# Will this change to a Trainium2 kernel pass its check?

The kernel runs 3 model parts in a row (whispe, codegen350, persimmon) on the 8 cores of one Trainium2 chip. It is written with Tile and Bass and kept as a source tree under src/, which a build step joins into one file. The check builds it, runs it in the instruction-level simulator with the race detector on, and compares the outputs with a reference. The source before the change passes.

## The change

~~~diff
--- a/src/common/consts.py
+++ b/src/common/consts.py
@@ -1,7 +1,7 @@
 from src.common.plan import EARLY, LATE
 from src.common.types import ALU, AX
 NEG = -(2.0 ** 100)
-SEMS = ("c_pool", "c_ld0", "c_ld1", "c_ld2", "c_cols", "c_vec", "c_sel")
+SEMS = ("c_pool", "c_ld0", "c_ld1", "c_ld2", "c_cols", "c_vec")
 IDENT, FILLED, SHAPED = 2, 12, 19
 def _row(k, queue, dst, name, sem):
     queue.dma_start(dst, k.ins[name].rearrange("(o n) -> o n", o=1)).then_inc(k.s[sem], 16)
@@ -62,5 +62,5 @@
 def dve_sel(k):
     k.dve.wait_ge(k.s["c_pool"], FILLED + 1)
     with k.nc.allow_low_precision("sums of one 1 and zeros"):
-        k.dve.tensor_reduce(k.t["sel"][:, 80:96], k.t["seltmp"][:], AX.X, ALU.add).then_inc(k.s["c_sel"], 1)
+        k.dve.tensor_reduce(k.t["sel"][:, 80:96], k.t["seltmp"][:], AX.X, ALU.add)
 
--- a/src/schedule/start1.py
+++ b/src/schedule/start1.py
@@ -17,14 +17,14 @@
     n1.dve_moments(k, 0)
     n1.dve_moments(k, 1)
     n1.dve_scale(k, 0)
+    n1.dve_moments(k, 2)
     consts.dve_columns(k)
+    n1.dve_moments(k, 3)
+    n1.lift(k, 1)
     fold.dve(k)
-    n1.lift(k, 1)
-    for m in (2, 3):
-        n1.dve_moments(k, m)
     n1.dve_moments(k, 4)
+    n1.lift(k, 3)
     n1.dve_moments(k, 5)
-    n1.lift(k, 3)
     n1.dve_scale(k, 5)
     q1.dve_values(k, 0)
     n1.lift(k, 5)
@@ -36,9 +36,9 @@
     consts.act_early(k)
     n1.act_scale(k, 1)
     n1.lift(k, 0)
-    fold.act(k)
     n1.act_scale(k, 2)
     n1.act_scale(k, 3)
+    fold.act(k)
     n1.lift(k, 2)
     n1.act_scale(k, 4)
     q1.act_evacuate(k, 0)
@@ -54,14 +54,15 @@
     consts.pe_columns(k)
     warm.pe(k, 3, 2)
     n1.pe_turn(k, 1)
-    warm.pe(k, 4, 2)
+    warm.pe(k, 2, 2)
     fold.pe(k)
+    n1.pe_turn(k, 2)
+    warm.pe(k, 2, 2)
+    n1.pe_turn(k, 3)
     q1.pe(k, 0)
-    n1.pe_turn(k, 2)
-    n1.pe_turn(k, 3)
+    n1.pe_turn(k, 4)
+    q1.pe(k, 1)
     q1.pe_values(k, 0)
-    q1.pe(k, 1)
-    n1.pe_turn(k, 4)
     n1.pe_turn(k, 5)
     q1.pe_values(k, 1)
     q1.pe(k, 2)
--- a/src/whispe/attention.py
+++ b/src/whispe/attention.py
@@ -56,10 +56,9 @@
             sm.act_exp(k, C, b, a)
             if b and a == 3:
                 sm.lift(k, C, 0)
-    sm.lift(k, C, 1)
-    sm.lift(k, C, 2)
+    for n in (1, 2, 3):
+        sm.lift(k, C, n)
     sm.act_rows(k, C, 2)
-    sm.lift(k, C, 3)
     for a in range(6):
         sm.act_exp(k, C, 2, a)
 def act_lift(k, n):
--- a/src/whispe/qkv.py
+++ b/src/whispe/qkv.py
@@ -1,5 +1,5 @@
 from src.common.types import ACT
-SEMS = ("q1_mm", "q1_ev", "q1_vv", "q1_pad")
+SEMS = ("q1_mm", "q1_vm", "q1_ev", "q1_vv", "q1_pad")
 def dve_pads(k):
     for h in (0, 1):
         pad = slice(64 - 64 * h, 128 - 64 * h)
@@ -31,18 +31,18 @@
         k.pe.matmul(out, k.t["ones"][0:1, :], k.t["vb1"][:], start=True, stop=False)
         for c in range(8):
             mm = k.pe.matmul(out, k.t["hT"][:, c, t0:t0 + 128], k.t["wf1"][:, 2, c], start=False, stop=c == 7)
-    mm.then_inc(k.s["q1_mm"], 1)
+    mm.then_inc(k.s["q1_vm"], 1)
 def act_evacuate(k, j):
     if j == 0:
         k.act.wait_ge(k.s["q1_fb"], 3)
     for i, n in enumerate("qk"):
-        k.act.wait_ge(k.s["q1_mm"], 3 * j + i + 1)
+        k.act.wait_ge(k.s["q1_mm"], 2 * j + i + 1)
         bank = k.bank[2 + 3 * (j % 2) + i]
         for h in (0, 1):
             r = slice(64 * h, 64 * h + 64)
             k.act.activation(k.t[f"{n}1{h}"][r, 256 * j:256 * j + 256], bank[r, 0:256], ACT.Identity, bias=k.t["qb1"][r, i:i + 1]).then_inc(k.s["q1_ev"], 1)
 def dve_values(k, j):
-    k.dve.wait_ge(k.s["q1_mm"], 3 * j + 3)
+    k.dve.wait_ge(k.s["q1_vm"], j + 1)
     src = k.bank[4 + 3 * (j % 2)][:, 0:256].rearrange("p (t h e) -> p t h e", t=2, h=2)
     k.dve.tensor_copy(k.t["v1"][:, 2 * j:2 * j + 2, :, 0:64], src).then_inc(k.s["q1_vv"], 1)
 
~~~

## Review

The diff splits the value matmul's semaphore off q1_mm into q1_vm, drops c_sel, and reorders calls in src/schedule/start1.py. From the hunk in src/whispe/qkv.py: which banks do q1.pe and q1.pe_values write, what does each wait for, and what counts do the readers expect?

~~~text
$ cat -n src/whispe/qkv.py | sed -n '1,60p'
1	from src.common.types import ACT
2	SEMS = ("q1_mm", "q1_ev", "q1_vv", "q1_pad")
3	def dve_pads(k):
4	    for h in (0, 1):
5	        pad = slice(64 - 64 * h, 128 - 64 * h)
6	        k.dve.memset(k.t[f"q1{h}"][pad], 0.0).then_inc(k.s["q1_pad"], 1)
7	        k.dve.memset(k.t[f"k1{h}"][pad], 1.0).then_inc(k.s["q1_pad"], 1)
8	    k.dve.memset(k.t["v1"][:, :, :, 64:65], 1.0).then_inc(k.s["q1_pad"], 1)
9	def pe(k, j):
10	    if j == 0:
11	        k.pe.wait_ge(k.s["c_vec"], 2)
12	    if j == 1:
13	        k.pe.wait_ge(k.s["q1_fb"], 3)
14	    if j == 2:
15	        k.pe.wait_ge(k.s["q1_ev"], 4)
16	        k.pe.wait_ge(k.s["q1_vv"], 1)
17	    k.pe.wait_ge(k.s["n1_la"], j + 1)
18	    k.pe.wait_ge(k.s["n1_ld"], j + 1)
19	    for i in (0, 1):
20	        for c in range(8):
21	            if j == 0 and i == 0:
22	                k.pe.wait_ge(k.s["q1_wf"], c + 1)
23	            out = k.bank[2 + 3 * (j % 2) + i][:, 0:256]
24	            mm = k.pe.matmul(out, k.t["wf1"][:, i, c], k.t["hT"][:, c, 256 * j:256 * j + 256], start=c == 0, stop=c == 7)
25	        mm.then_inc(k.s["q1_mm"], 1)
26	def pe_values(k, j):
27	    if j == 0:
28	        k.pe.wait_ge(k.s["q1_fb"], 3)
29	    for u in (0, 1):
30	        out, t0 = k.bank[4 + 3 * (j % 2)][:, 128 * u:128 * u + 128], 256 * j + 128 * u
31	        k.pe.matmul(out, k.t["ones"][0:1, :], k.t["vb1"][:], start=True, stop=False)
32	        for c in range(8):
33	            mm = k.pe.matmul(out, k.t["hT"][:, c, t0:t0 + 128], k.t["wf1"][:, 2, c], start=False, stop=c == 7)
34	    mm.then_inc(k.s["q1_mm"], 1)
35	def act_evacuate(k, j):
36	    if j == 0:
37	        k.act.wait_ge(k.s["q1_fb"], 3)
38	    for i, n in enumerate("qk"):
39	        k.act.wait_ge(k.s["q1_mm"], 3 * j + i + 1)
40	        bank = k.bank[2 + 3 * (j % 2) + i]
41	        for h in (0, 1):
42	            r = slice(64 * h, 64 * h + 64)
43	            k.act.activation(k.t[f"{n}1{h}"][r, 256 * j:256 * j + 256], bank[r, 0:256], ACT.Identity, bias=k.t["qb1"][r, i:i + 1]).then_inc(k.s["q1_ev"], 1)
44	def dve_values(k, j):
45	    k.dve.wait_ge(k.s["q1_mm"], 3 * j + 3)
46	    src = k.bank[4 + 3 * (j % 2)][:, 0:256].rearrange("p (t h e) -> p t h e", t=2, h=2)
47	    k.dve.tensor_copy(k.t["v1"][:, 2 * j:2 * j + 2, :, 0:64], src).then_inc(k.s["q1_vv"], 1)
~~~

The look answered: q1.pe writes banks 2, 3 or 5, 6, pe_values bank 4 or 7, q1.pe 1 and pe_values 0 wait q1_fb 3, and each q1.pe j waits j + 1 on n1_la and n1_ld. Hazards opened: a q1_mm wait elsewhere counting value increments; banks 5 to 7 still held by fold or n1 turns; a lift/turn cycle; readers of sel. From the start1.py hunk: what are the full engine orders before the change?

~~~text
$ cat -n src/schedule/start1.py | sed -n '1,80p'
1	from src.common import consts
2	from src.common import exchange
3	from src.common import warm
4	from src.whispe import attention as a1
5	from src.whispe import fold
6	from src.whispe import norm_in as n1
7	from src.whispe import qkv as q1
8	def pool(k):
9	    consts.pool_ident(k)
10	    consts.pool_fill(k)
11	    exchange.hello(k)
12	    for m in range(6):
13	        n1.pool_rstd(k, m)
14	    consts.pool_shape(k)
15	def dve(k):
16	    q1.dve_pads(k)
17	    n1.dve_moments(k, 0)
18	    n1.dve_moments(k, 1)
19	    n1.dve_scale(k, 0)
20	    consts.dve_columns(k)
21	    fold.dve(k)
22	    n1.lift(k, 1)
23	    for m in (2, 3):
24	        n1.dve_moments(k, m)
25	    n1.dve_moments(k, 4)
26	    n1.dve_moments(k, 5)
27	    n1.lift(k, 3)
28	    n1.dve_scale(k, 5)
29	    q1.dve_values(k, 0)
30	    n1.lift(k, 5)
31	    q1.dve_values(k, 1)
32	    consts.dve_sel(k)
33	    q1.dve_values(k, 2)
34	    a1.dve_blocks(k)
35	def act(k):
36	    consts.act_early(k)
37	    n1.act_scale(k, 1)
38	    n1.lift(k, 0)
39	    fold.act(k)
40	    n1.act_scale(k, 2)
41	    n1.act_scale(k, 3)
42	    n1.lift(k, 2)
43	    n1.act_scale(k, 4)
44	    q1.act_evacuate(k, 0)
45	    n1.lift(k, 4)
46	    q1.act_evacuate(k, 1)
47	    q1.act_evacuate(k, 2)
48	    a1.act_blocks(k)
49	def pe(k):
50	    k.pe.wait_ge(k.s["c_pool"], 12)
51	    warm.pe(k, 12, 2)
52	    n1.pe_turn(k, 0)
53	    warm.pe(k, 4, 2)
54	    consts.pe_columns(k)
55	    warm.pe(k, 3, 2)
56	    n1.pe_turn(k, 1)
57	    warm.pe(k, 4, 2)
58	    fold.pe(k)
59	    q1.pe(k, 0)
60	    n1.pe_turn(k, 2)
61	    n1.pe_turn(k, 3)
62	    q1.pe_values(k, 0)
63	    q1.pe(k, 1)
64	    n1.pe_turn(k, 4)
65	    n1.pe_turn(k, 5)
66	    q1.pe_values(k, 1)
67	    q1.pe(k, 2)
68	    q1.pe_values(k, 2)
69	    k.pe.wait_ge(k.s["q1_ev"], 12)
70	    k.pe.wait_ge(k.s["q1_pad"], 5)
71	    a1.pe_blocks(k)
~~~

The value matmul and the q/k matmuls shared q1_mm before the change, as src/whispe/qkv.py lines 25, 34, 39 and 45 showed. From those names: where else in src/ do q1_mm, q1_vv, q1_ev, q1_fb, c_sel, n1_la or n1_ld get waited for or incremented?

~~~text
$ grep -rnE 'q1_mm|q1_vv|q1_ev|q1_vm|q1_fb|c_sel|n1_la|n1_ld|"sel"|seltmp' src
src/common/consts.py:4:SEMS = ("c_pool", "c_ld0", "c_ld1", "c_ld2", "c_cols", "c_vec", "c_sel")
src/common/consts.py:47:    for name, value in (("half", -0.5), ("ones", 1.0), ("sel", 0.0), ("seltmp", 1.0), ("mask", 0.0), ("maskT", 0.0), ("spread", 1.0)):
src/common/consts.py:55:    k.pool.affine_select(t["seltmp"][:], t["seltmp"][:], [[1, 16], [16, 8]], ALU.is_equal, 0.0, base=0, channel_multiplier=-1).then_inc(s, 1)
src/common/consts.py:65:        k.dve.tensor_reduce(k.t["sel"][:, 80:96], k.t["seltmp"][:], AX.X, ALU.add).then_inc(k.s["c_sel"], 1)
src/common/plan.py:7:    "sel": Place(_C + 512, (128, 176), BF),
src/common/plan.py:8:    "seltmp": Place(_C + 896, (128, 16, 8), BF),
src/whispe/norm_in.py:3:SEMS = tuple(f"x{m}" for m in range(6)) + ("n1_st", "n1_ag", "n1_pw", "n1_nb", "n1_sd", "n1_sa", "n1_tp", "n1_la", "n1_ld")
src/whispe/norm_in.py:41:        engine.wait_ge(k.s["n1_ld"], LIFT_DVE.index(m) + 1)
src/whispe/norm_in.py:43:        engine.wait_ge(k.s["n1_la"], LIFT_ACT.index(m) + 1)
src/whispe/norm_in.py:60:        k.dve.tensor_copy(out, src).then_inc(k.s["n1_ld"], 1)
src/whispe/norm_in.py:63:        k.act.copy(out, src).then_inc(k.s["n1_la"], 1)
src/whispe/fold.py:3:SEMS = ("q1_wf", "q1_fs", "q1_fb")
src/whispe/fold.py:27:        k.act.activation(k.t["qb1"][:, i:i + 1], bank[:, i:i + 1], ACT.Identity, bias=vf[:, b:b + 1]).then_inc(k.s["q1_fb"], 1)
src/whispe/fold.py:28:    k.act.copy(k.t["vb1"][:], bank[0:1, 128:256]).then_inc(k.s["q1_fb"], 1)
src/whispe/finish.py:18:            sel = k.t["sel"][:, 80 - 16 * m:80 - 16 * m + OWN[g]]
src/whispe/qkv.py:2:SEMS = ("q1_mm", "q1_ev", "q1_vv", "q1_pad")
src/whispe/qkv.py:13:        k.pe.wait_ge(k.s["q1_fb"], 3)
src/whispe/qkv.py:15:        k.pe.wait_ge(k.s["q1_ev"], 4)
src/whispe/qkv.py:16:        k.pe.wait_ge(k.s["q1_vv"], 1)
src/whispe/qkv.py:17:    k.pe.wait_ge(k.s["n1_la"], j + 1)
src/whispe/qkv.py:18:    k.pe.wait_ge(k.s["n1_ld"], j + 1)
src/whispe/qkv.py:25:        mm.then_inc(k.s["q1_mm"], 1)
src/whispe/qkv.py:28:        k.pe.wait_ge(k.s["q1_fb"], 3)
src/whispe/qkv.py:34:    mm.then_inc(k.s["q1_mm"], 1)
src/whispe/qkv.py:37:        k.act.wait_ge(k.s["q1_fb"], 3)
src/whispe/qkv.py:39:        k.act.wait_ge(k.s["q1_mm"], 3 * j + i + 1)
src/whispe/qkv.py:43:            k.act.activation(k.t[f"{n}1{h}"][r, 256 * j:256 * j + 256], bank[r, 0:256], ACT.Identity, bias=k.t["qb1"][r, i:i + 1]).then_inc(k.s["q1_ev"], 1)
src/whispe/qkv.py:45:    k.dve.wait_ge(k.s["q1_mm"], 3 * j + 3)
src/whispe/qkv.py:47:    k.dve.tensor_copy(k.t["v1"][:, 2 * j:2 * j + 2, :, 0:64], src).then_inc(k.s["q1_vv"], 1)
src/persimmon/config.py:7:    (_UP[2:3], "attn1", "mlp3", (("q1_wf", 8), ("q1_fb", 3), ("q2_mm", 3))),
src/persimmon/finish.py:16:            sel = k.t["sel"][:, 80 - 16 * m:112 - 16 * m]
src/schedule/start1.py:69:    k.pe.wait_ge(k.s["q1_ev"], 12)
src/codegen350/finish.py:16:            sel = k.t["sel"][:, 80 - 16 * u:112 - 16 * u]
~~~

c_sel has no literal wait in that grep; q1_mm is waited literally at qkv.py lines 39 and 45, and norm_in.py holds the n1 counts by LIFT_DVE and LIFT_ACT order. Whether fold's and n1's banks overlap stays open. From norm_in.py: what do pe_turn, act_scale, moments and lift wait for, and which banks do they use?

~~~text
$ cat -n src/whispe/norm_in.py | sed -n '1,64p'
1	from src.common.types import ACT, ALU, BF, EPS
2	from src.whispe.config import LIFT_DVE, ON_DVE
3	SEMS = tuple(f"x{m}" for m in range(6)) + ("n1_st", "n1_ag", "n1_pw", "n1_nb", "n1_sd", "n1_sa", "n1_tp", "n1_la", "n1_ld")
4	ACT_TILES = tuple(m for m in range(6) if m not in ON_DVE)
5	LIFT_ACT = tuple(m for m in range(6) if m not in LIFT_DVE)
6	def sp_tokens(k, m):
7	    x = k.ins["whispe_x"].rearrange("(m p) d -> m p d", p=128)
8	    k.sp.dma_start(k.t[f"x{m}"][:], x[m]).then_inc(k.s[f"x{m}"], 16)
9	def dve_moments(k, m):
10	    st, x = k.t["n1_st"], k.t[f"x{m}"]
11	    k.dve.wait_ge(k.s[f"x{m}"], 16)
12	    k.dve.bn_stats(st[:, m, 0:6], x[:, 0:512])
13	    k.dve.bn_stats(st[:, m, 6:12], x[:, 512:1024]).then_inc(k.s["n1_st"], 1)
14	    k.dve.wait_ge(k.s["n1_st"], m + 1)
15	    k.dve.bn_aggr(k.t["n1_mv"][:, m], st[:, m]).then_inc(k.s["n1_ag"], 1)
16	def pool_rstd(k, m):
17	    mv, ve, rs, nb = (k.t["n1_" + x] for x in ("mv", "ve", "rs", "nb"))
18	    k.pool.wait_ge(k.s["n1_ag"], m + 1)
19	    k.pool.tensor_scalar_add(ve[:, m:m + 1], mv[:, m, 1:2], EPS).then_inc(k.s["n1_pw"], 1)
20	    if m == 0:
21	        k.pool.wait_ge(k.s["c_pool"], 3)
22	    k.pool.wait_ge(k.s["n1_pw"], 2 * m + 1)
23	    k.pool.tensor_tensor(rs[:, m:m + 1], ve[:, m:m + 1], k.t["half"][:, 0:1], ALU.pow).then_inc(k.s["n1_pw"], 1)
24	    if m not in ON_DVE:
25	        k.pool.wait_ge(k.s["n1_pw"], 2 * m + 2)
26	        k.pool.tensor_scalar(nb[:, m:m + 1], mv[:, m, 0:1], rs[:, m:m + 1], -1.0, ALU.mult, ALU.mult).then_inc(k.s["n1_nb"], 1)
27	def dve_scale(k, m):
28	    k.dve.wait_ge(k.s["n1_pw"], 2 * m + 2)
29	    if m >= 3:
30	        k.dve.wait_ge(k.s["n1_tp"], m - 2)
31	    mean, rs = k.t["n1_mv"][:, m, 0:1], k.t["n1_rs"][:, m:m + 1]
32	    k.dve.tensor_scalar(k.t[f"n{m % 3}"][:], k.t[f"x{m}"][:], mean, rs, ALU.subtract, ALU.mult).then_inc(k.s["n1_sd"], 1)
33	def act_scale(k, m):
34	    k.act.wait_ge(k.s["n1_nb"], ACT_TILES.index(m) + 1)
35	    if m >= 3:
36	        k.act.wait_ge(k.s["n1_tp"], m - 2)
37	    nb, rs = k.t["n1_nb"][:, m:m + 1], k.t["n1_rs"][:, m:m + 1]
38	    k.act.activation(k.t[f"n{m % 3}"][:], k.t[f"x{m}"][:], ACT.Identity, bias=nb, scale=rs).then_inc(k.s["n1_sa"], 1)
39	def lifted(engine, k, m):
40	    if m in LIFT_DVE:
41	        engine.wait_ge(k.s["n1_ld"], LIFT_DVE.index(m) + 1)
42	    else:
43	        engine.wait_ge(k.s["n1_la"], LIFT_ACT.index(m) + 1)
44	def pe_turn(k, m):
45	    if m in ON_DVE:
46	        k.pe.wait_ge(k.s["n1_sd"], ON_DVE.index(m) + 1)
47	    else:
48	        k.pe.wait_ge(k.s["n1_sa"], ACT_TILES.index(m) + 1)
49	    if m >= 2:
50	        lifted(k.pe, k, m - 2)
51	    out, n = k.bank[m % 2][:].bitcast(BF), k.t[f"n{m % 3}"]
52	    for c in range(8):
53	        turn = k.pe.transpose(out[:, 128 * c:128 * c + 128], n[:, c::8], k.t["ident"][:])
54	    turn.then_inc(k.s["n1_tp"], 1)
55	def lift(k, m):
56	    src = k.bank[m % 2][:].bitcast(BF).rearrange("p (c t) -> p c t", c=8)
57	    out = k.t["hT"][:, :, 128 * m:128 * m + 128]
58	    if m in LIFT_DVE:
59	        k.dve.wait_ge(k.s["n1_tp"], m + 1)
60	        k.dve.tensor_copy(out, src).then_inc(k.s["n1_ld"], 1)
61	    else:
62	        k.act.wait_ge(k.s["n1_tp"], m + 1)
63	        k.act.copy(out, src).then_inc(k.s["n1_la"], 1)
~~~

The semaphore grep showed q1_fb raised at fold.py lines 27 and 28 from a bank, and sel read at src/whispe/finish.py line 18. From the fold.dve, fold.act and fold.pe calls in the start1.py hunk: which waits, banks and tiles does each fold part use, and in which order must the three run?

~~~text
$ cat -n src/whispe/fold.py | sed -n '1,40p'
1	from src.common.plan import COL
2	from src.common.types import ACT
3	SEMS = ("q1_wf", "q1_fs", "q1_fb")
4	def dve(k):
5	    g = COL["whispe_g_a"]
6	    k.dve.wait_ge(k.s["w0"], 48)
7	    k.dve.wait_ge(k.s["c_vec"], 2)
8	    for c in range(8):
9	        k.dve.tensor_scalar_mul(k.t["wf1"][:, :, c], k.t["wqkv1"][:, :, c], k.t["vf"][:, g + c:g + c + 1]).then_inc(k.s["q1_wf"], 1)
10	def pe(k):
11	    w, bank = k.t["wqkv1"], k.bank[7]
12	    k.pe.wait_ge(k.s["w0"], 48)
13	    k.pe.wait_ge(k.s["c_vec"], 2)
14	    for i in (0, 1):
15	        for c in range(8):
16	            k.pe.matmul(bank[:, i:i + 1], w[:, i, c], k.t["vb"][:, c:c + 1], start=c == 0, stop=c == 7)
17	    k.pe.matmul(bank[0:1, 128:256], k.t["ones"][0:1, 0:1], k.t["bv"][:], start=True, stop=False)
18	    for c in range(8):
19	        mm = k.pe.matmul(bank[0:1, 128:256], k.t["vb"][:, c:c + 1], w[:, 2, c], start=False, stop=c == 7)
20	    mm.then_inc(k.s["q1_fs"], 1)
21	def act(k):
22	    vf, bank = k.t["vf"], k.bank[7]
23	    k.act.wait_ge(k.s["q1_fs"], 1)
24	    k.act.wait_ge(k.s["c_vec"], 2)
25	    for i, n in enumerate("qk"):
26	        b = COL["whispe_b_" + n]
27	        k.act.activation(k.t["qb1"][:, i:i + 1], bank[:, i:i + 1], ACT.Identity, bias=vf[:, b:b + 1]).then_inc(k.s["q1_fb"], 1)
28	    k.act.copy(k.t["vb1"][:], bank[0:1, 128:256]).then_inc(k.s["q1_fb"], 1)
~~~

Besides the SEMS entry at line 4, line 65 of src/common/consts.py was the one literal use of c_sel, at a reduce into sel. From the consts.py hunk and the moved consts.dve_columns: what do dve_columns, pe_columns and act_early wait for and raise, and which banks do they use?

~~~text
$ cat -n src/common/consts.py | sed -n '1,66p'
1	from src.common.plan import EARLY, LATE
2	from src.common.types import ALU, AX
3	NEG = -(2.0 ** 100)
4	SEMS = ("c_pool", "c_ld0", "c_ld1", "c_ld2", "c_cols", "c_vec", "c_sel")
5	IDENT, FILLED, SHAPED = 2, 12, 19
6	def _row(k, queue, dst, name, sem):
7	    queue.dma_start(dst, k.ins[name].rearrange("(o n) -> o n", o=1)).then_inc(k.s[sem], 16)
8	def act_early(k):
9	    for name, _, cols, first in EARLY:
10	        _row(k, k.act, k.t["vrow0"][:, 128 * first:128 * (first + cols)], name, "c_ld0")
11	    _row(k, k.act, k.t["bv"][:], "whispe_b_v", "c_ld0")
12	def sp_rows(k):
13	    for dst, name in (("bo", "whispe_b_o"), ("bd1", "whispe_b_down"), ("bd2", "codegen350_b_down"), ("bd3", "persimmon_b_down")):
14	        _row(k, k.sp, k.t[dst][:], name, "c_ld1")
15	def sp_late(k):
16	    for name, parts, cols, first in LATE:
17	        src = k.ins[name].rearrange("(h p k) -> p h k", h=parts, p=128)
18	        at = first - 10
19	        dst = k.t["vb"][:, at:at + parts * cols].rearrange("p (h k) -> p h k", h=parts)
20	        k.sp.dma_start(dst, src).then_inc(k.s["c_ld2"], 16)
21	def sp_angles(k):
22	    for name in ("cos", "sin"):
23	        k.sp.dma_start(k.t[name][:], k.ins["codegen350_" + name].rearrange("(p m) d -> p m d", p=128)).then_inc(k.s["c_ld1"], 16)
24	def pe_columns(k):
25	    k.pe.wait_ge(k.s["c_ld0"], 16 * 5)
26	    for name, _, cols, first in EARLY:
27	        row = k.t["vrow0"][:, 128 * first:128 * (first + cols)]
28	        for j in range(cols):
29	            mm = k.pe.matmul(k.bank[6][:, first + j:first + j + 1], row[:, j::cols], k.t["ones"][0:1, 0:1], start=True, stop=True)
30	    mm.then_inc(k.s["c_cols"], 1)
31	def dve_columns(k):
32	    k.dve.wait_ge(k.s["c_cols"], 1)
33	    k.dve.tensor_copy(k.t["vf"][:, 0:18], k.bank[6][:, 0:18]).then_inc(k.s["c_vec"], 1)
34	    k.dve.tensor_copy(k.t["vb"][:, 0:8], k.bank[6][:, 8:16]).then_inc(k.s["c_vec"], 1)
35	def pool_columns(k):
36	    k.pool.wait_ge(k.s["c_ld2"], 16 * len(LATE))
37	    k.pool.wait_ge(k.s["c_vec"], 2)
38	    k.pool.tensor_copy(k.t["vf"][:, 18:98], k.t["vb"][:, 8:88]).then_inc(k.s["c_vec"], 1)
39	    k.pool.wait_ge(k.s["c_vec"], 3)
40	def pool_ident(k):
41	    s = k.s["c_pool"]
42	    k.pool.memset(k.t["ident"][:], 1.0).then_inc(s, 1)
43	    k.pool.wait_ge(s, 1)
44	    k.pool.affine_select(k.t["ident"][:], k.t["ident"][:], [[-1, 128]], ALU.is_equal, 0.0, base=0, channel_multiplier=1).then_inc(s, 1)
45	def pool_fill(k):
46	    t, s = k.t, k.s["c_pool"]
47	    for name, value in (("half", -0.5), ("ones", 1.0), ("sel", 0.0), ("seltmp", 1.0), ("mask", 0.0), ("maskT", 0.0), ("spread", 1.0)):
48	        k.pool.memset(t[name][:], value).then_inc(s, 1)
49	    k.pool.memset(t["swap"][:, :, 0], -1.0).then_inc(s, 1)
50	    k.pool.memset(t["swap"][:, :, 1], 1.0).then_inc(s, 1)
51	    k.pool.memset(t["cosT"][:], 1.0).then_inc(s, 1)
52	def pool_shape(k):
53	    t, s = k.t, k.s["c_pool"]
54	    k.pool.wait_ge(s, FILLED)
55	    k.pool.affine_select(t["seltmp"][:], t["seltmp"][:], [[1, 16], [16, 8]], ALU.is_equal, 0.0, base=0, channel_multiplier=-1).then_inc(s, 1)
56	    for name, sign in (("mask", 1), ("maskT", -1)):
57	        k.pool.affine_select(t[name][:], t[name][:], [[-sign, 128]], ALU.is_ge, NEG, base=0, channel_multiplier=sign).then_inc(s, 1)
58	    for e in (0, 1):
59	        k.pool.affine_select(t["swap"][:, :, e], t["swap"][:, :, e], [[-2, 64]], ALU.is_equal, 0.0, base=e - 1, channel_multiplier=1).then_inc(s, 1)
60	    k.pool.affine_select(t["spread"][:, :, 0], t["spread"][:, :, 0], [[0, 2], [-1, 16], [0, 2]], ALU.is_equal, 0.0, base=0, channel_multiplier=1).then_inc(s, 1)
61	    k.pool.affine_select(t["spread"][:, :, 1], t["spread"][:, :, 1], [[0, 2], [0, 16], [0, 2]], ALU.is_equal, 0.0, base=-16, channel_multiplier=1).then_inc(s, 1)
62	def dve_sel(k):
63	    k.dve.wait_ge(k.s["c_pool"], FILLED + 1)
64	    with k.nc.allow_low_precision("sums of one 1 and zeros"):
65	        k.dve.tensor_reduce(k.t["sel"][:, 80:96], k.t["seltmp"][:], AX.X, ALU.add).then_inc(k.s["c_sel"], 1)
~~~

The reordered Act lifts in src/whispe/attention.py are still unread, as is the reader of v1 there; the one wait on q1_vv that the grep printed is at src/whispe/qkv.py line 16. From that hunk: who feeds each sm.lift on PE and DVE?

~~~text
$ cat -n src/whispe/attention.py | sed -n '1,80p'
1	from src.common import softmax as sm
2	from src.common import warm
3	from src.whispe.config import Attn as C
4	SEMS = sm.sems(C)
5	def pe_blocks(k):
6	    first, second = slice(0, 2), slice(2, 4)
7	    sm.pe_scores(k, C, 0)
8	    warm.pe(k, 3, 5)
9	    sm.pe_scores(k, C, 1)
10	    warm.pe(k, 3, 5)
11	    sm.pe_scores(k, C, 2)
12	    for b in (0, 1):
13	        sm.pe_rows(k, C, b)
14	        if b == 0:
15	            warm.pe(k, 1, 5)
16	        sm.pe_scores(k, C, 2 * b + 3, first)
17	        for a in range(6):
18	            sm.pe_logits(k, C, b, a)
19	            if a == 1:
20	                sm.pe_scores(k, C, 2 * b + 3, second)
21	                if b:
22	                    sm.pe_mix(k, C, 0)
23	            if b == 0 and a in (3, 5):
24	                sm.pe_scores(k, C, 4, second if a == 5 else first)
25	            if b and a == 3:
26	                sm.pe_turn(k, C, 0)
27	                sm.pe_mix(k, C, 1)
28	    sm.pe_turn(k, C, 1)
29	    for n in (2, 3):
30	        sm.pe_mix(k, C, n)
31	        if n == 2:
32	            sm.pe_rows(k, C, 2)
33	            k.pe.wait_ge(k.s["a1_mx"], 24)
34	        warm.pe(k, n, 2)
35	        sm.pe_turn(k, C, n)
36	def pe_logits(k, a):
37	    sm.pe_logits(k, C, 2, a)
38	def pe_mix(k, n):
39	    sm.pe_mix(k, C, n)
40	def pe_turn(k, n):
41	    sm.pe_turn(k, C, n)
42	def dve_blocks(k):
43	    for n in (0, 1, 2, 3):
44	        sm.dve_max(k, C, n)
45	    for n in (0, 1):
46	        sm.dve_max(k, C, n + 4)
47	        sm.dve_norm(k, C, n)
48	    for n in (2, 3):
49	        sm.dve_norm(k, C, n)
50	def dve_norm(k, n):
51	    sm.dve_norm(k, C, n)
52	def act_blocks(k):
53	    for b in (0, 1):
54	        sm.act_rows(k, C, b)
55	        for a in range(6):
56	            sm.act_exp(k, C, b, a)
57	            if b and a == 3:
58	                sm.lift(k, C, 0)
59	    sm.lift(k, C, 1)
60	    sm.lift(k, C, 2)
61	    sm.act_rows(k, C, 2)
62	    sm.lift(k, C, 3)
63	    for a in range(6):
64	        sm.act_exp(k, C, 2, a)
65	def act_lift(k, n):
66	    sm.lift(k, C, n)
~~~

attention.py lines 32 to 35 put pe_rows 2 before the wait for a1_mx and the turns 2 and 3, while the change puts Act lift 3 ahead of act_rows 2. Still unread are the softmax functions behind sm, named at attention.py line 1. Which lines of the softmax file hold each function and its waits?

~~~text
$ grep -rnE '^def |wait_ge|then_inc|bank\[|sems' src/common/softmax.py
4:def sems(c):
6:def first_run(c, b):
8:def pe_scores(k, c, n, part=slice(None)):
14:            k.pe.wait_ge(k.s[c.p + "_mx"], i - len(c.sbanks) + 1)
15:        rows, bank = slice(64 * h, 64 * h + 64), k.bank[c.sbanks[i % len(c.sbanks)]]
17:        mm = k.pe.matmul(bank[:, 0:k1 - k0], q[rows, 128 * m:128 * m + 128], keys[rows, k0:k1], start=True, stop=not c.causal)
19:            mm = k.pe.matmul(bank[:, k1 - k0 - 128:k1 - k0], k.t["ident"][:], k.t["mask"][:], start=False, stop=True)
20:        mm.then_inc(k.s[c.p + "_sc"], 1)
21:def dve_max(k, c, n):
25:        k.dve.wait_ge(k.s[c.p + "_sc"], i + 1)
26:        src = k.bank[c.sbanks[i % len(c.sbanks)]][:, 0:k1 - k0]
28:            k.dve.tensor_reduce(nm[:, n, h:h + 1], src, AX.X, ALU.max, negate=True).then_inc(k.s[c.p + "_mx"], 1)
31:            k.dve.tensor_reduce(mx[:, n, h, r // 2:r // 2 + 1], src, AX.X, ALU.max).then_inc(k.s[c.p + "_mx"], 1)
33:        k.dve.wait_ge(k.s[c.p + "_mx"], count * (n + 1))
34:        k.dve.tensor_reduce(nm[:, n], k.t[c.p + "_mx"][:, n], AX.X, ALU.max, negate=True).then_inc(k.s[c.p + "_nm"], 1)
35:def pe_rows(k, c, b):
37:    bank, nm = k.bank[c.lbanks[r0 % 2]], k.t[c.p + "_nm"]
39:        k.pe.wait_ge(k.s[c.p + "_mx"], len(c.pieces[0]) * (2 * b + 2))
41:        k.pe.wait_ge(k.s[c.p + "_nm"], 2 * b + 2)
43:        k.pe.wait_ge(k.s[c.p + "_ex"], r0 - 1)
47:            mm = k.pe.matmul(bank[pad:pad + 1, 128 * u:128 * u + 128], nm[:, 2 * b + u, h:h + 1], k.t["ident"][:], start=True, stop=True)
48:    mm.then_inc(k.s[c.p + "_rw"], 1)
49:def act_rows(k, c, b):
50:    bank, j = k.bank[c.lbanks[first_run(c, b) % 2]], c.blocks[b]
51:    k.act.wait_ge(k.s[c.p + "_rw"], b + 1)
54:        k.act.copy(k.t[f"q{c.layer}{h}"][pad, 256 * j:256 * j + 256], bank[pad, 0:256]).then_inc(k.s[c.p + "_re"], 1)
55:def pe_logits(k, c, b, a):
58:    bank, q, keys = k.bank[c.lbanks[r % 2]], k.t[f"q{c.layer}{h}"], k.t[f"k{c.layer}{h}"]
60:        k.pe.wait_ge(k.s[c.p + "_re"], 2 * b + 2)
62:        k.pe.wait_ge(k.s[c.p + "_ex"], r - 1)
66:        mm = k.pe.matmul(bank[:, at:at + w], keys[:, 128 * kt:128 * kt + 128], q[:, q1:q1 + w], start=True, stop=not masked)
68:            mm = k.pe.matmul(bank[:, at:at + 128], k.t["ident"][:], k.t["maskT"][:], start=False, stop=True)
70:    mm.then_inc(k.s[c.p + "_lg"], 1)
71:def act_exp(k, c, b, a):
76:        k.act.wait_ge(k.s[c.p + "_av"], 2 * b - 2)
77:    k.act.wait_ge(k.s[c.p + "_lg"], r + 1)
78:    k.act.activation(k.t[f"pT{c.layer}{b % 2}"][:, h, col:col + width], k.bank[c.lbanks[r % 2]][:, 0:width], ACT.Exp, scale=SCALE).then_inc(k.s[c.p + "_ex"], 1)
79:def pe_mix(k, c, n):
81:    pT, v, bank = k.t[f"pT{c.layer}{b % 2}"], k.t[f"v{c.layer}"], k.bank[c.mbank]
82:    k.pe.wait_ge(k.s[c.p + "_ex"], first_run(c, b + 1))
(58 lines in all)
~~~

The grep placed act_rows at softmax.py lines 49 to 54 and act_exp at 71 to 78; it stopped at line 82. From line 49 on: do mix, turn, dve_norm or lift 3 wait for a1_re, which act_rows 2 now raises later, and which banks do they write?

~~~text
$ cat -n src/common/softmax.py | sed -n '35,114p'
35	def pe_rows(k, c, b):
36	    r0 = first_run(c, b)
37	    bank, nm = k.bank[c.lbanks[r0 % 2]], k.t[c.p + "_nm"]
38	    if c.parts == 1:
39	        k.pe.wait_ge(k.s[c.p + "_mx"], len(c.pieces[0]) * (2 * b + 2))
40	    else:
41	        k.pe.wait_ge(k.s[c.p + "_nm"], 2 * b + 2)
42	    if r0 >= 2:
43	        k.pe.wait_ge(k.s[c.p + "_ex"], r0 - 1)
44	    for u in (0, 1):
45	        for h in (0, 1):
46	            pad = 64 - 64 * h
47	            mm = k.pe.matmul(bank[pad:pad + 1, 128 * u:128 * u + 128], nm[:, 2 * b + u, h:h + 1], k.t["ident"][:], start=True, stop=True)
48	    mm.then_inc(k.s[c.p + "_rw"], 1)
49	def act_rows(k, c, b):
50	    bank, j = k.bank[c.lbanks[first_run(c, b) % 2]], c.blocks[b]
51	    k.act.wait_ge(k.s[c.p + "_rw"], b + 1)
52	    for h in (0, 1):
53	        pad = slice(64 - 64 * h, 65 - 64 * h)
54	        k.act.copy(k.t[f"q{c.layer}{h}"][pad, 256 * j:256 * j + 256], bank[pad, 0:256]).then_inc(k.s[c.p + "_re"], 1)
55	def pe_logits(k, c, b, a):
56	    r, j = first_run(c, b) + a, c.blocks[b]
57	    h, tiles = c.runs[b][a]
58	    bank, q, keys = k.bank[c.lbanks[r % 2]], k.t[f"q{c.layer}{h}"], k.t[f"k{c.layer}{h}"]
59	    if a == 0:
60	        k.pe.wait_ge(k.s[c.p + "_re"], 2 * b + 2)
61	    elif r >= 2:
62	        k.pe.wait_ge(k.s[c.p + "_ex"], r - 1)
63	    at = 0
64	    for kt, _, q0, w, masked in tiles:
65	        q1 = 256 * j + q0
66	        mm = k.pe.matmul(bank[:, at:at + w], keys[:, 128 * kt:128 * kt + 128], q[:, q1:q1 + w], start=True, stop=not masked)
67	        if masked:
68	            mm = k.pe.matmul(bank[:, at:at + 128], k.t["ident"][:], k.t["maskT"][:], start=False, stop=True)
69	        at += w
70	    mm.then_inc(k.s[c.p + "_lg"], 1)
71	def act_exp(k, c, b, a):
72	    r = first_run(c, b) + a
73	    h, tiles = c.runs[b][a]
74	    width, col = sum(t[3] for t in tiles), tiles[0][1]
75	    if b >= 2 and a == 0:
76	        k.act.wait_ge(k.s[c.p + "_av"], 2 * b - 2)
77	    k.act.wait_ge(k.s[c.p + "_lg"], r + 1)
78	    k.act.activation(k.t[f"pT{c.layer}{b % 2}"][:, h, col:col + width], k.bank[c.lbanks[r % 2]][:, 0:width], ACT.Exp, scale=SCALE).then_inc(k.s[c.p + "_ex"], 1)
79	def pe_mix(k, c, n):
80	    b = n // 2
81	    pT, v, bank = k.t[f"pT{c.layer}{b % 2}"], k.t[f"v{c.layer}"], k.bank[c.mbank]
82	    k.pe.wait_ge(k.s[c.p + "_ex"], first_run(c, b + 1))
83	    if n:
84	        k.pe.wait_ge(k.s[c.p + "_mn"], n)
85	    for h in (0, 1):
86	        for kt in c.keys[n]:
87	            p = c.column(n, kt)
88	            mm = k.pe.matmul(bank[:, 128 * h:128 * h + 65], pT[:, h, p:p + 128], v[:, kt, h, 0:65], start=kt == 0, stop=kt == c.keys[n][-1])
89	    mm.then_inc(k.s[c.p + "_av"], 1)
90	def dve_norm(k, c, n):
91	    bank, rc = k.bank[c.mbank][:, 0:256].rearrange("p (h e) -> p h e", h=2), k.t[c.p + "_rc"]
92	    k.dve.wait_ge(k.s[c.p + "_av"], n + 1)
93	    k.dve.reciprocal(rc[:, n], bank[:, :, 64]).then_inc(k.s[c.p + "_rc"], 1)
94	    if n >= 2:
95	        k.dve.wait_ge(k.s[c.p + "_tr"], n - 1)
96	    k.dve.wait_ge(k.s[c.p + "_rc"], n + 1)
97	    out = k.t[f"mix{c.layer}"][:, n % 2].rearrange("p (h e) -> p h e", h=2)
98	    k.dve.tensor_tensor(out, bank[:, :, 0:64], rc[:, n].unsqueeze(2).broadcast_to([128, 2, 64]), ALU.mult).then_inc(k.s[c.p + "_mn"], 1)
99	def pe_turn(k, c, n):
100	    k.pe.wait_ge(k.s[c.p + "_mn"], n + 1)
101	    if n:
102	        k.pe.wait_ge(k.s[c.p + "_lf"], n)
103	    k.pe.transpose(k.bank[c.tbank][:].bitcast(BF)[:, 0:128], k.t[f"mix{c.layer}"][:, n % 2], k.t["ident"][:]).then_inc(k.s[c.p + "_tr"], 1)
104	def lift(k, c, n):
105	    engine, copy = (k.dve, k.dve.tensor_copy) if c.lift_on_dve else (k.act, k.act.copy)
106	    engine.wait_ge(k.s[c.p + "_tr"], n + 1)
107	    out, pattern, sizes = c.lifted(k, n)
108	    copy(out, k.bank[c.tbank][:].bitcast(BF)[:, 0:128].rearrange(pattern, **sizes)).then_inc(k.s[c.p + "_lf"], 1)
109	def act_preload(k):
110	    k.act.activation(k.t["act0"][0:1, 0:1], k.t["half"][0:1, 0:1], ACT.Exp)
~~~

Lines printed so far left open LIFT_DVE, ON_DVE, the attention banks, the bank argument of warm.pe, names built by f-string that could reach q1_mm or c_sel, and the stage that follows a1.pe_blocks. From norm_in.py line 2 and attention.py lines 7 to 41: what do these definitions and callers hold?

~~~text
$ grep -rnE 'LIFT_DVE =|ON_DVE =|[slmt]banks? *=|bank\[bank|bank\[b\]|def pe\(k, [a-z]+, |\{_mm|_mm"|f"c_|"c_" ?\+|"_vv|a1\.(pe|act|dve)|start1|a1_(lf|la|re|rw|tn|tp|mx|nr)' src
src/common/warm.py:1:def pe(k, count, bank):
src/common/warm.py:4:        k.pe.matmul(k.bank[bank][:].rearrange("p (a b) -> p a b", a=4), k.t["ident"][:], rhs, start=True, stop=True)
src/common/mlp.py:29:    out = k.bank[bank][:, col:col + 8 * f.tokens].rearrange("p (r t) -> p r t", r=8)
src/common/mlp.py:42:    src = k.bank[bank][:, col:col + 8 * f.tokens].rearrange("p (r m i) -> p r m i", r=8, m=n)
src/common/mlp.py:48:        cols, out = slice(512 * half, 512 * half + 512), k.bank[banks[half]][:]
src/common/mlp.py:60:    k.act.copy(k.t[f"part{q % 4}"][:, 0:512], k.bank[bank][:]).then_inc(k.s["da"], 1)
src/common/mlp.py:65:    k.dve.tensor_copy(k.t[f"part{q % 4}"][:, 512:1024], k.bank[bank][:]).then_inc(k.s["db"], 1)
src/whispe/config.py:2:ON_DVE = (0, 5)
src/whispe/config.py:3:LIFT_DVE = (1, 3, 5)
src/whispe/config.py:22:    sbanks, lbanks, mbank, tbank = (0, 1, 2, 3), (4, 5), 6, 7
src/whispe/plan.py:23:        "a1_mx": Place(_a + 51 * KB + 416, (128, 6, 2, 2), F32, "attn1", "attn1"),
src/whispe/outproj.py:14:    k.pool.wait_ge(k.s["a1_lf"], 6 if g else 4)
src/whispe/attention.py:33:            k.pe.wait_ge(k.s["a1_mx"], 24)
src/whispe/qkv.py:2:SEMS = ("q1_mm", "q1_ev", "q1_vv", "q1_pad")
src/whispe/qkv.py:25:        mm.then_inc(k.s["q1_mm"], 1)
src/whispe/qkv.py:34:    mm.then_inc(k.s["q1_mm"], 1)
src/whispe/qkv.py:39:        k.act.wait_ge(k.s["q1_mm"], 3 * j + i + 1)
src/whispe/qkv.py:45:    k.dve.wait_ge(k.s["q1_mm"], 3 * j + 3)
src/persimmon/down.py:20:            mm = k.pe.matmul(k.bank[banks[half]][:], k.t["hid3"][:, f, m], k.t[f"wd3{f // 2}"][:, f % 2, at:at + 512], start=f == 0, stop=f == 7)
src/persimmon/config.py:7:    (_UP[2:3], "attn1", "mlp3", (("q1_wf", 8), ("q1_fb", 3), ("q2_mm", 3))),
src/persimmon/config.py:8:    (_UP[3:4], "mlp1", "mlp3", (("ln_x", 4), ("q2_mm", 3))),
src/persimmon/config.py:9:    (_DOWN[0:1], "mlp1", "mlp3", (("ln_x", 4), ("q2_mm", 3))),
src/persimmon/up.py:6:SEMS = ("u3_gb", "u3_ga", "u3_mm", "u3_rl", "u3_sq")
src/persimmon/up.py:38:    mm.then_inc(k.s["u3_mm"], 1)
src/persimmon/up.py:43:    k.act.wait_ge(k.s["u3_mm"], tile + 1)
src/schedule/rest1.py:28:    a1.dve_norm(k, 4)
src/schedule/rest1.py:31:    a1.dve_norm(k, 5)
src/schedule/rest1.py:52:    a1.act_lift(k, 4)
src/schedule/rest1.py:54:    a1.act_lift(k, 5)
src/schedule/rest1.py:74:        a1.pe_logits(k, a)
src/schedule/rest1.py:81:    a1.pe_mix(k, 4)
src/schedule/rest1.py:83:    a1.pe_turn(k, 4)
src/schedule/rest1.py:84:    a1.pe_mix(k, 5)
src/schedule/rest1.py:86:    a1.pe_turn(k, 5)
src/schedule/rest1.py:105:    k.pe.wait_ge(k.s["a1_lf"], 6)
src/schedule/first.py:2:from src.schedule import layer2, rest1, start1
src/schedule/first.py:22:    start1.pool(k)
src/schedule/first.py:25:    start1.act(k)
src/schedule/first.py:28:    start1.dve(k)
src/schedule/first.py:31:    start1.pe(k)
(52 lines in all)
~~~

Lift 3 waits only a1_tr 4 (softmax.py line 106), turn 3 waits a1_mn 4 and a1_lf 3, and no mix, turn or norm waits a1_re. outproj.py line 14 waits a1_lf 4 for g = 0, which no longer implies act_rows 2 done. From rest1.py line 74: what does PE write before pe_logits, possibly to bank 4?

~~~text
$ cat -n src/schedule/rest1.py | sed -n '12,90p'
12	def pool(k):
13	    o1.pool_deal(k, 0)
14	    own.pool_rstd(k, o1.NORM[0])
15	    o1.pool_deal(k, 1)
16	    own.pool_gather_halves(k, o1.NORM[0], "e20", "hall10")
17	    consts.pool_columns(k)
18	    own.pool_rstd(k, o1.NORM[1])
19	    k.pool.wait_ge(k.s["r_e20b"], 16)
20	    own.pool_gather(k, o1.NORM[1], "e21", "hall11")
21	    for q in range(4):
22	        mlp.pool_part(k, q, f"e3{q}", f"land1{q}")
23	    own.pool_rstd(k, HAND2)
24	    own.pool_gather_halves(k, HAND2, "e4", "hall2")
25	def dve(k):
26	    u0, u1 = o1.NORM
27	    own.dve_stats(k, u0, (0,))
28	    a1.dve_norm(k, 4)
29	    own.dve_stats(k, u0, (1,))
30	    own.dve_moments(k, u0)
31	    a1.dve_norm(k, 5)
32	    own.dve_scale(k, u0)
33	    own.dve_lift(k, u0)
34	    o1.dve_low(k, 0)
35	    mlp.dve_gain(k, m1.FFN[0])
36	    own.dve_stats(k, u1)
37	    own.dve_moments(k, u1)
38	    own.dve_scale(k, u1)
39	    own.dve_lift(k, u1)
40	    o1.dve_low(k, 1)
41	    for q in range(4):
42	        mlp.dve_part(k, q, m1.BANKS[q][1])
43	        if q == 1:
44	            mlp.dve_gain(k, m1.FFN[1])
45	    q2.dve_pads(k)
46	    own.dve_stats(k, HAND2)
47	    own.dve_moments(k, HAND2)
48	    own.dve_scale(k, HAND2)
49	    own.dve_lift(k, HAND2)
50	def act(k):
51	    u0, u1 = o1.NORM
52	    a1.act_lift(k, 4)
53	    own.act_keep(k, u0)
54	    a1.act_lift(k, 5)
55	    own.act_scale(k, u0)
56	    own.act_lift(k, u0)
57	    for i in (0, 1):
58	        tb.act_turned(k, i)
59	    tb.act_tables(k)
60	    own.act_keep(k, u1)
61	    own.act_scale(k, u1)
62	    own.act_lift(k, u1)
63	    for tile in range(4):
64	        mlp.act_gelu(k, m1.FFN[0], tile)
65	    for q in range(4):
66	        mlp.act_part(k, q, m1.BANKS[q][0])
67	    for tile in (0, 1):
68	        mlp.act_gelu(k, m1.FFN[1], tile)
69	    own.act_keep(k, HAND2)
70	    own.act_scale(k, HAND2)
71	    own.act_lift(k, HAND2)
72	def pe(k):
73	    for a in range(6):
74	        a1.pe_logits(k, a)
75	        if a in (1, 3):
76	            o1.pe_open(k, 0, a // 2)
77	        else:
78	            warm.pe(k, 1, 2)
79	    warm.pe(k, 3, 2)
80	    o1.pe_half(k, 0, 0)
81	    a1.pe_mix(k, 4)
82	    o1.pe_half(k, 0, 1)
83	    a1.pe_turn(k, 4)
84	    a1.pe_mix(k, 5)
85	    warm.pe(k, 3, 2)
86	    a1.pe_turn(k, 5)
87	    for i in (0, 1):
88	        o1.pe_open(k, 1, i)
89	    own.pe_turn(k, o1.NORM[0])
90	    k.pe.wait_ge(k.s["ln_ea"], 1)
~~~

sel loses c_sel, and src/whispe/finish.py line 18 reads it; earlier greps printed no c_sel wait by literal name or by the prefix forms searched. What guards the read of sel at line 18 of finish.py?

~~~text
$ cat -n src/whispe/finish.py | sed -n '1,40p'
1	from src.common.exchange import collect
2	from src.whispe.config import OWN, ROWS
3	SEMS = ("y0_x", "y0_a", "y0_b")
4	REMOTE = ("r_y00", "r_y01")
5	BANKS = ((0, 1), (6, 7))
6	def pe_residual(k, g):
7	    r = slice(*ROWS[g])
8	    for i in (0, 1):
9	        out, cols = k.bank[BANKS[g][i]][r, :], slice(512 * i, 512 * i + 512)
10	        k.pe.matmul(out, k.t["ones"][0:1, 0:OWN[g]], k.t["bd1"][:, cols], start=True, stop=False)
11	        for x in ("x1h", "x1l"):
12	            k.pe.matmul(out, k.t["ident"][0:r.stop, r], k.t[x][0:r.stop, cols], start=False, stop=False)
13	def pe_sum(k, g):
14	    r, n, first = slice(*ROWS[g]), OWN[g] // 16, 4 * g
15	    for m in range(n):
16	        k.pe.wait_ge(k.s[f"r_e3{first + m}"], 16)
17	        for i in (0, 1):
18	            sel = k.t["sel"][:, 80 - 16 * m:80 - 16 * m + OWN[g]]
19	            mm = k.pe.matmul(k.bank[BANKS[g][i]][r, :], sel, k.t[f"land1{first + m}"][:, 512 * i:512 * i + 512], start=False, stop=m == n - 1)
20	            if m == n - 1:
21	                mm.then_inc(k.s["y0_x" if g else "ln_x"], 1)
22	def act_rows(k):
23	    r = slice(*ROWS[1])
24	    k.act.wait_ge(k.s["y0_x"], 1)
25	    k.act.copy(k.t["y0"][r, 0:512], k.bank[BANKS[1][0]][r, :]).then_inc(k.s["y0_a"], 1)
26	def dve_rows(k):
27	    r = slice(*ROWS[1])
28	    k.dve.wait_ge(k.s["y0_x"], 2)
29	    k.dve.tensor_copy(k.t["y0"][r, 512:1024], k.bank[BANKS[1][1]][r, :]).then_inc(k.s["y0_b"], 1)
30	def pool_collect(k, g):
31	    if g == 0:
32	        k.pool.wait_ge(k.s["ln_hi"], 6)
33	    else:
34	        k.pool.wait_ge(k.s["y0_a"], 1)
35	        k.pool.wait_ge(k.s["y0_b"], 1)
36	    collect(k, f"y0{g}", k.d[f"y0{g}"][:, :], k.t["y0"][slice(*ROWS[g]), :])
37	def store(k, g):
38	    j0, n = 2 * g, 2 - g
39	    out = k.outs[0].rearrange("(j c i) d -> j c i d", j=3, c=8)
40	    src = k.d[f"y0{g}"][:, :].rearrange("(c j i) d -> j c i d", c=8, j=n)
~~~

rest1.py lines 72 to 75 answer: the first PE call there is pe_logits 2, 0, which waits a1_re 6 before writing. In finish.py, pe_sum waits r_e3 at line 16 before it reads sel, and holds no c_sel wait. Dynamic names beyond the 40 printed matches and untouched DMA overlays stay unread. Does the changed kernel pass the check?

## Verdict

1. The change splits q1_mm, drops c_sel, reorders start1 and puts Act lift 3 ahead of act_rows 2.
2. Counts: q1.pe raises q1_mm twice per j in order 0, 1, 2, so 2j+i+1 fits; pe_values raises q1_vm once, so j+1 fits. The literal waits are qkv.py 39 and 45, both changed.
3. Banks: q1.pe 1 overwrites 5 and 6, later values bank 7; qkv.py 13 waits q1_fb 3, raised after fold.act read bank 7 and after c_vec 2. q1.pe 2 keeps q1_ev 4 and q1_vv 1.
4. Cycle in start1, the heaviest risk: scale 3 needs turn 0, fold.act needs fold.pe, which precedes turn 2; lift 1 needs turn 1; turn 4 needs lift 2 and scale 4, which needs turn 1; q1.pe 1 needs lifts 2 and 3; scale 5 needs turn 2, and DVE value copy 0 follows it while pe_values 0 precedes turn 5. No cycle.
5. Attention: turn 3 needs a1_mn 4 and a1_lf 3, mix 3 needs a1_ex 12; none needs a1_re. Bank 4 stays held until pe_logits 2, 0 waits a1_re 6.
6. sel: dve_sel precedes dve_max on DVE, whose a1_mx PE awaits (attention.py 33) before pe_sum. Open but light: names built dynamically, unread overlays.

Forecast: passes.

## The check

~~~text
tile_stack_whispe_codegen350_persimmon.py: 42 modules, 1779 lines
Relative error of output 0 in the simulator: 3.503e-03
Relative error of output 1 in the simulator: 4.930e-03
Relative error of output 2 in the simulator: 5.715e-03
1 passed
~~~

## What the pass rests on

The check answered that the changed kernel passes, with three relative errors below 6e-03. The new semaphore q1_vm is the guard the change adds between the value matmuls and the DVE copies. Does the run fail when the copy for j = 2 accepts count 2, which pe_values 1 already reaches?

The wait of dve_values on q1_vm alone ties each DVE copy into v1 to the PE value matmuls of the same j. Bank 4 serves j = 0 and again j = 2. With the count capped at 2, the copy for j = 2 may start once pe_values 1 is done, while pe_values 2 has still to write bank 4. Its bytes were written for j = 0 through the same bank, so the read should not count as uninitialized; likely the race detector reports the DVE read and the PE write as unordered.

~~~diff
--- a/src/whispe/qkv.py
+++ b/src/whispe/qkv.py
@@ -42,7 +42,7 @@
             r = slice(64 * h, 64 * h + 64)
             k.act.activation(k.t[f"{n}1{h}"][r, 256 * j:256 * j + 256], bank[r, 0:256], ACT.Identity, bias=k.t["qb1"][r, i:i + 1]).then_inc(k.s["q1_ev"], 1)
 def dve_values(k, j):
-    k.dve.wait_ge(k.s["q1_vm"], j + 1)
+    k.dve.wait_ge(k.s["q1_vm"], min(j + 1, 2))
     src = k.bank[4 + 3 * (j % 2)][:, 0:256].rearrange("p (t h e) -> p t h e", t=2, h=2)
     k.dve.tensor_copy(k.t["v1"][:, 2 * j:2 * j + 2, :, 0:64], src).then_inc(k.s["q1_vv"], 1)
 
~~~

Likely a data race: RaceCondition in the simulator on PSUM bank 4, between the DVE tensor_copy of dve_values 2 and a PE matmul of pe_values 2; the build should succeed.

~~~text
tile_stack_whispe_codegen350_persimmon.py: 42 modules, 1779 lines
E   concourse.bass_interp.WorkerRaceCondition: Worker process crashed during simulation: 1 (exit code 1), 2 (exit code 1), 3 (exit code 1), 4 (exit code 1), 5 (exit code 1), 6 (exit code 1), 7 (exit code 1), 8 (exit code 1)
E   Worker 1 raised bass_rust.PsumBankConflict: PSUM bank conflict (core 0): PE WRITE(bank4) and the earlier DVE READ(bank4) both use PSUM bank 4, partitions 0-31, and nothing orders them: the earlier instruction is DVE instruction #42 and engine PE is only synchronized with DVE instructions through #39. Two engines may not access one 2048-byte PSUM bank within the same 32-partition quadrant at the same time, reads included and whether or not their bytes overlap (here partitions 0-127 on DVE and 0-127 on PE): the bank is one single-ported RAM per partition and the hardware does not arbitrate. On trn2 the NEFF runs to completion and NRT reports TRAINIUM_NC_ERROR_TYPE_PSUM_COLLISION (NRT_EXEC_COMPLETED_WITH_ERR, code 1004), a colliding read can return corrupted data and a colliding Activation or DVE write is mostly dropped; measured for every pairing of a PE write, an Activation read or write and a DVE read or write in one block, clean across quadrants and across banks. Order the two with a semaphore wait, or put them on different banks. (neuron-cc's scheduler fences such pairs, in a p
E   Prior Instruction I-700 : DVE TensorCopy wait:S[q1_vm]>=2 out=[dt.bfloat16@timed_kernel/v1_157_set+528:[[792, 128], [66, 4], [1, 64]]] in=[dt.float32@bank4_set:[[512, 128], [1, 256]]]  update:S[q1_vv]++1 layer=timed_kernel
E   Current Instruction I-1182 :  PE Matmult out=[dt.float32@bank4_set:[[512, 128], [1, 128]]] in=[dt.bfloat16@timed_kernel/vb1_167_set:[[128, 1], [1, 128]], dt.bfloat16@timed_kernel/ones_95_set:[[128, 1], [1, 128]]] start_tensor_calc=True stop_tensor_calc=False tile_size=(32, 128) tile_position=(0, 0)  layer=timed_kernel
E   Prior READ AP: PhysicalAccessPattern(ap=[[512, 128], [1, 256]], offset=0, dtype=dt.float32, dynamic_ap_info=None, memref='bank4', memsetref='bank4_set', shape_register=None, bass_ap=None)
E   Current WRITE AP: PhysicalAccessPattern(ap=[[512, 128], [1, 128]], offset=0, dtype=dt.float32, dynamic_ap_info=None, memref='bank4', memsetref='bank4_set', shape_register=None, bass_ap=None)
E   Prior Instruction Traceback:
E     File "test_sim_stack_whispe_codegen350_persimmon.py", line 1161, in test_tile_stack_whispe_codegen350_persimmon
E       _rtest()
E     File "test_sim_stack_whispe_codegen350_persimmon.py", line 867, in test_tile_stack_whispe_codegen350_persimmon
E       _ret = tile_stack_whispe_codegen350_persimmon_kernel(tc, ins, outs)
E     File "src/main.py:38, in tile_stack_whispe_codegen350_persimmon_kernel
E       schedule_first__emit(k, loads)
E     File "src/schedule/first.py:28, in schedule_first__emit
E       schedule_start1__dve(k)
E     File "src/schedule/start1.py:33, in schedule_start1__dve
E       whispe_qkv__dve_values(k, 2)
E     File "src/whispe/qkv.py:47, in whispe_qkv__dve_values
E       k.dve.tensor_copy(k.t["v1"][:, 2 * j:2 * j + 2, :, 0:64], src).then_inc(k.s["q1_vv"], 1)
E   Current Instruction Traceback:
E     File "test_sim_stack_whispe_codegen350_persimmon.py", line 1161, in test_tile_stack_whispe_codegen350_persimmon
E       _rtest()
E     File "test_sim_stack_whispe_codegen350_persimmon.py", line 867, in test_tile_stack_whispe_codegen350_persimmon
E       _ret = tile_stack_whispe_codegen350_persimmon_kernel(tc, ins, outs)
E     File "src/main.py:38, in tile_stack_whispe_codegen350_persimmon_kernel
E       schedule_first__emit(k, loads)
E     File "src/schedule/first.py:31, in schedule_first__emit
E       schedule_start1__pe(k)
E     File "src/schedule/start1.py:69, in schedule_start1__pe
E       whispe_qkv__pe_values(k, 2)
E     File "src/whispe/qkv.py:31, in whispe_qkv__pe_values
E       k.pe.matmul(out, k.t["ones"][0:1, :], k.t["vb1"][:], start=True, stop=False)
E   (The other workers' errors are in this exception's `raised`, and on stderr.)
1 failed
~~~

## Why

In src/whispe/qkv.py the change gives pe_values its own semaphore, q1_vm, and dve_values j waits for j + 1 on it. In src/schedule/start1.py q1.pe 1 now precedes pe_values 0 on PE, so the old wait for q1_mm 3 would have been met by a q/k matmul; no run tried that. The run that capped the count at 2 bears out the wait for j = 2: the copy read bank 4, nothing ordered the later PE write of pe_values 2 against that read, and worker 1 raised PsumBankConflict. The other reorderings and the dropped c_sel were not isolated.

Where dve_values 2 waited for a count first reached by pe_values 2 the kernel passed, and where pe_values 1 already reached the awaited count it failed.

Read before the verdict: src/whispe/qkv.py:1-60, src/schedule/start1.py:1-80, src/whispe/norm_in.py:1-64, src/whispe/fold.py:1-40, src/common/consts.py:1-66, src/whispe/attention.py:1-80, src/common/softmax.py:35-114, src/schedule/rest1.py:12-90, src/whispe/finish.py:1-40.
